# Will this change to a Trainium2 kernel pass its check?

The kernel runs 3 model parts in a row (loftr, wavlm, wan) on the 8 cores of one Trainium2 chip. It is written with Tile and Bass and kept as a source tree under src/, which a build step joins into one file. The check builds it, runs it in the instruction-level simulator with the race detector on, and compares the outputs with a reference. The source before the change passes.

## The change

~~~diff
--- a/src/common/direct.py
+++ b/src/common/direct.py
@@ -7,22 +7,23 @@
     return get_dma_mask_from_physical(physical(arm, src), physical(arm, dst))
 def arrivals(arm, rank, targets):
     return sum(bin(engines(arm, s, rank)).count("1") for s in range(8) if rank in targets(s))
-def send_all(tc, cc, parcels, targets, acquire):
-    got, sent = cc.sems
+def send_all(tc, cc, parcels, targets, outs):
+    *slots, sent = cc.sems
     for arm in tc.SwitchCoreId([mybir.EngineType.Pool], n=NODE):
         rank = arm.logical % 8
         count = 0
-        for to in targets(rank):
-            pa = PhysicalAddress.from_phys(physical(arm, to), node_id=0)
-            mask = engines(arm, rank, to)
-            for dst, src in parcels(rank):
+        for got, (dst, src) in zip(slots, parcels(rank)):
+            for to in targets(rank):
+                pa = PhysicalAddress.from_phys(physical(arm, to), node_id=0)
+                mask = engines(arm, rank, to)
                 cc.remote_dma(dst, src, remote_sem=got, local_sem=sent, pid=pa.pnc, routing_id=pa.rid, dma_engine_mask=mask)
                 count += bin(mask).count("1")
         if count:
             cc.wait_inc(sent, count, acquire_for_writing=[src for _, src in parcels(rank)], block_collective=True)
         else:
-            cc.wait_entry_barrier(synchronizes=acquire)
-        total = arrivals(arm, rank, targets) * len(parcels(rank))
-        if total:
-            cc.wait_inc(got, total, acquire=acquire)
+            cc.wait_entry_barrier(synchronizes=outs)
+        total = arrivals(arm, rank, targets)
+        for got, out in zip(slots, outs):
+            if total:
+                cc.wait_inc(got, total, acquire=[out])
 
--- a/src/common/exchange.py
+++ b/src/common/exchange.py
@@ -47,9 +47,9 @@
         with ExitStack() as stack:
             if self.last is not None:
                 stack.enter_context(tc.issue_after(self.last))
-            self._take(2, stream)
+            self._take(len(outs) + 1, stream)
             cc = stack.enter_context(tc.collective(
-                replica_groups=ALL, shared_outs=outs, sems=2, stream=stream, alternate_barrier_sems=True))
+                replica_groups=ALL, shared_outs=outs, sems=len(outs) + 1, stream=stream, alternate_barrier_sems=True))
             send_all(tc, cc, parcels, targets, outs)
     def finish(self):
         for stream in list(self.open):
--- a/src/common/ffn.py
+++ b/src/common/ffn.py
@@ -39,20 +39,17 @@
         if n % CHUNK == CHUNK - 1:
             act.holds(dst, at=act.n)
             dve.holds(dst, at=dve.n)
-def fold(h, k, *, parts, bias, banks):
-    nc, pe = h.nc, h.pe
-    counts = []
-    for b, bank in enumerate(banks):
-        nc.tensor.matmul(
-            bank[:, 0:384], lhsT=bias, rhs=k["pick64"][0 : bias.shape[0], b * 6 : b * 6 + 6, :], start=True, stop=False,
-            skip_group_check=True,
-        )
-        for c in range(2):
-            for r in range(8):
-                ins = nc.tensor.matmul(
-                    bank[:, c * 192 : c * 192 + 192], lhsT=k["ident"][:, :], rhs=parts[2 * b + c][:, r, :, :], start=False,
-                    stop=r == 7, skip_group_check=True,
-                )
-        counts.append(pe.up(ins))
-    return counts
+def fold(h, k, *, parts, bias, bank, first=0):
+    nc = h.nc
+    nc.tensor.matmul(
+        bank[:, 0:384], lhsT=bias, rhs=k["pick64"][0 : bias.shape[0], first : first + 6, :], start=True, stop=False,
+        skip_group_check=True,
+    )
+    for c, part in enumerate(parts):
+        for r in range(8):
+            ins = nc.tensor.matmul(
+                bank[:, c * 192 : c * 192 + 192], lhsT=k["ident"][:, :], rhs=part[:, r, :, :], start=False, stop=r == 7,
+                skip_group_check=True,
+            )
+    return h.pe.up(ins)
 
--- a/src/schedule.py
+++ b/src/schedule.py
@@ -124,13 +124,15 @@
         y0.store(nc.sync, outs[0][8 * NA :, :], NA, NB)
         y1.store(nc.sync, outs[1][:, :])
     wan.keep_warm(h, k, 10)
-    wan.clear_rows(h, n)
+    x.settle()
     wan.feed_forward(h, k, n)
     x.scatter(*((flat(n[f"n_parts{c}"]), flat(n[f"n_part{c}"])) for c in range(4)))
     wan.finish(h, k, n)
-    x.direct([n["n_yall"][:, :, :]], lambda rank: [(n["n_yall"][:, rank, :], n["n_ynat"][:, :])], lambda rank: [0], "root")
+    yall = [n[f"n_yall{b}"] for b in range(2)]
+    x.direct([y[:, :, :] for y in yall], lambda rank: [(y[:, rank, :], n[f"n_ynat{b}"][:, :]) for b, y in enumerate(yall)],
+             lambda rank: [0], "root")
     x.finish()
-    for half in range(2):
-        dst = outs[2][:, half * 768 : half * 768 + 768].rearrange("(r p) f -> p r f", p=NA)
-        (nc.sync, nc.scalar)[half].dma_start(out=dst, in_=n["n_yall"][half * 64 : half * 64 + 64, :, :])
+    for b, y in enumerate(yall):
+        dst = outs[2][:, b * 768 : b * 768 + 768].rearrange("(r p) f -> p r f", p=NA)
+        (nc.sync, nc.scalar)[b].dma_start(out=dst, in_=y[:, :, :])
 
--- a/src/wan/close.py
+++ b/src/wan/close.py
@@ -11,15 +11,18 @@
     )
 def finish(h, k, t):
     nc, pe, act, dve = h.nc, h.pe, h.act, h.dve
-    done = ffn.fold(h, k, parts=[t[f"n_parts{c}"] for c in range(4)], bias=t["n_bias"][:, 3, :], banks=h.bank[0:2])
-    have = gated(h, t, banks=h.bank[0:2], done=done, gate=GATE2, base=lambda b: t["n_x3"][:, 6 * b : 6 * b + 6, :], out="n_x2")
-    view = h.bank[2][:, 0:384].bitcast(BF16)
+    parts = [t[f"n_parts{c}"] for c in range(4)]
     for b in range(2):
-        act.wait(dve, have[b])
-        pe.wait(act, act.up(nc.scalar.copy(t["n_y"][:, 6 * b : 6 * b + 6, :], t["n_x2"][:, 6 * b : 6 * b + 6, :])))
+        bank, turned = h.bank[b], h.bank[2 + b]
+        done = ffn.fold(h, k, parts=parts[2 * b : 2 * b + 2], bias=t["n_bias"][:, 3, :], bank=bank, first=6 * b)
+        cols = slice(6 * b, 6 * b + 6)
+        (have,) = gated(h, t, banks=[bank], done=[done], gate=GATE2 + 6 * b, base=lambda _, c=cols: t["n_x3"][:, c, :], out="n_x2", at=6 * b)
+        act.wait(dve, have)
+        pe.wait(act, act.up(nc.scalar.copy(t["n_y"][:, cols, :], t["n_x2"][:, cols, :])))
+        view = turned[0:N, 0:384].bitcast(BF16)
         for i in range(6):
-            out = view[b * N : b * N + N, i * 128 : i * 128 + 128]
-            ins = nc.tensor.transpose(out, t["n_y"][:, 6 * b + i, :], k["ident"][:, :])
-    act.wait(pe, pe.up(ins))
-    act.up(nc.scalar.copy(t["n_ynat"][:, :], view))
+            ins = nc.tensor.transpose(view[:, i * 128 : i * 128 + 128], t["n_y"][:, 6 * b + i, :], k["ident"][:, :])
+        act.wait(pe, pe.up(ins))
+        act.up(nc.scalar.copy(t[f"n_ynat{b}"][:, :], view))
+        act.holds(t[f"n_ynat{b}"], at=act.n)
 
--- a/src/wan/layer.py
+++ b/src/wan/layer.py
@@ -86,10 +86,6 @@
     with h.section("wan_zeros"):
         h.pool.up(h.nc.gpsimd.memset(t["n_q2p"][:, :, 1:3, :], 0.0))
         h.pool.holds(t["n_q2p"])
-def clear_rows(h, t):
-    with h.section("wan_clear"):
-        h.pool.up(h.nc.gpsimd.memset(t["n_yall"][:, :, :], 0.0))
-        h.pool.holds(t["n_yall"])
 def token_stages(h, k, t, w):
     with h.section("wan_tokens"):
         x2b = tokens.output(h, k, t, w["w_y"][:, :, :])
@@ -107,6 +103,11 @@
         bias = k["vecs2"][:, B_UP : B_UP + 5]
         x = _names(t, *(f"hg{c}" for c in range(4)))
         have = ffn.up(h, x=x, w=t["n_wup"], bias=bias, hid=t["n_hid"], tiles=UP_TILES, rows=UP_ROWS, banks=h.bank)
+        h.pool.wait(h.act, have[0])
+        for b in range(2):
+            ins = h.nc.gpsimd.memset(t[f"n_yall{b}"][:, :, :], 0.0)
+        h.pool.up(ins)
+        h.pool.holds(*_names(t, "yall0", "yall1"))
         part = _names(t, *(f"part{c}" for c in range(4)))
         ffn.down(h, hid=t["n_hid"], w=t["n_wdown"], part=part, tiles=UP_TILES, rows=UP_ROWS, banks=h.bank, have=have, reuse=UP_TILES)
         h.pe.holds(*x, *_names(t, "wup", "wdown", "hid"), *h.bank)
@@ -115,7 +116,7 @@
 def finish(h, k, t):
     with h.section("wan_finish"):
         close.finish(h, k, t)
-        h.pe.holds(*_names(t, "parts0", "parts1", "parts2", "parts3", "bias", "y"), k["pick64"], k["ident"], *h.bank[0:3])
-        h.act.holds(*_names(t, "x2", "y", "ynat"), *h.bank[0:3])
-        h.dve.holds(*_names(t, "x2", "x3", "mods"), *h.bank[0:3])
+        h.pe.holds(*_names(t, "parts0", "parts1", "parts2", "parts3", "bias", "y"), k["pick64"], k["ident"], *h.bank[0:4])
+        h.act.holds(*_names(t, "x2", "y"), *h.bank[0:4])
+        h.dve.holds(*_names(t, "x2", "x3", "mods"), *h.bank[0:4])
 
--- a/src/wan/plan.py
+++ b/src/wan/plan.py
@@ -67,7 +67,9 @@
     ("n_rs", [128, 64], F32, "AC", 22528),
     ("n_hid", [112, 5, 512], BF16, "WM", 18432),
     ("n_y", [128, 12, 64], BF16, "AC", 0),
-    ("n_ynat", [128, 768], BF16, "AC", 3072),
-    ("n_yall", [128, 8, 768], BF16, "WM", 0),
+    ("n_ynat0", [64, 768], BF16, "AC", 3072),
+    ("n_ynat1", [64, 768], BF16, "AC", 4608),
+    ("n_yall0", [64, 8, 768], BF16, "WM", 0),
+    ("n_yall1", [64, 8, 768], BF16, "AC", 6144),
 ]
 
--- a/src/wan/tokens.py
+++ b/src/wan/tokens.py
@@ -8,11 +8,11 @@
     return bank[:, 0 : 6 * n].rearrange("p (k n) -> p k n", n=n)
 def quarters(t, name):
     return lambda k: t[f"n_w{name}{k // 3}"][:, k % 3, :]
-def gated(h, t, *, banks, done, gate, base, out):
+def gated(h, t, *, banks, done, gate, base, out, at=0):
     nc, dve = h.nc, h.dve
     counts = []
     for b, bank in enumerate(banks):
-        cols = slice(6 * b, 6 * b + 6)
+        cols = slice(at + 6 * b, at + 6 * b + 6)
         dve.wait(h.pe, done[b])
         dve.then(nc.vector.tensor_tensor(
             t[out][:, cols, :], tiles(bank), t["n_mods"][:, gate + 6 * b : gate + 6 * b + 6].unsqueeze(2).to_broadcast([128, 6, N]), ALU.mult))
--- a/src/wavlm/close.py
+++ b/src/wavlm/close.py
@@ -30,7 +30,7 @@
 def finish(h, k, t):
     nc, pe, act, dve = h.nc, h.pe, h.act, h.dve
     bank = h.bank[2]
-    (done,) = ffn.fold(h, k, parts=[t["w_parts0"], t["w_parts1"]], bias=t["w_bias"][:, 4, :], banks=[bank])
+    done = ffn.fold(h, k, parts=[t["w_parts0"], t["w_parts1"]], bias=t["w_bias"][:, 4, :], bank=bank)
     dve.wait(pe, done)
     x2 = dve.up(nc.vector.tensor_tensor(
         t["w_x2"][:, :, :], bank[:, 0:384].rearrange("p (k n) -> p k n", n=N), t["w_n"][:, :, :], ALU.add))
~~~

## Review

The change splits n_yall and n_ynat in halves, moves the memset of n_yall into feed_forward, and gives each output its own semaphore. What does src/schedule.py set up around x.settle, wan.clear_rows and the final collectives?

~~~text
$ cat -n src/schedule.py | sed -n '60,139p'
60	        wavlm_loads.loads(s, w, ins, ("o",))
61	    wavlm.project(h, s, k, w, l["l_y"], l["l_y"][:, :, 0:NA])
62	    window(x, w)
63	    loftr.rows_out(h, k, l)
64	    wan.keep_warm(h, k, 10)
65	    wavlm.vector_table(h, k, w)
66	    wavlm.attention(h, k, w, l["l_y"], l["l_y"][:, :, 0:NA])
67	    with s.block(h, "stream_mod", gate=w["w_vn"], small=[s.late]):
68	        wan_loads.late_small(h, s.late, nc.sync, n, ins)
69	        wan_loads.mod_columns(s, n, ins, 0)
70	        wan_loads.mod_columns(s, n, ins, 1)
71	        wavlm_loads.ffn_loads(s, w, ins)
72	        wan_loads.slot_columns(h, s, n, ins)
73	    x.gather(*((flat(w[f"w_xg{c}"]), flat3(w[f"w_nb{c}"])) for c in range(2)))
74	    wan.cond(h, k, n)
75	    wan.modulation(h, k, n)
76	    x.gather((n["n_modg"][:, :].rearrange("p (r c) -> p r c", r=8), n["n_msend"][:, :]), stream="mod")
77	    y0.send(x, l["l_ynat"], w["w_xg1"][:, :, :, :])
78	    with s.block(h, "stream_cq0", gate=w["w_xg1"]):
79	        wan_loads.square(s, n, ins, "cq", range(0, 2))
80	    wavlm.feed_forward(h, k, w)
81	    x.scatter(*((flat(w[f"w_parts{c}"]), flat(w[f"w_part{c}"])) for c in range(2)))
82	    wan.rope_tables(h, k, n)
83	    wan.spread(h, k, n)
84	    wan.fold(h, n, range(0, 3))
85	    wan.keep_warm(h, k, 8)
86	    with s.block(h, "stream_cq2", gate=w["w_parts1"]):
87	        wan_loads.square(s, n, ins, "cq", range(2, 3))
88	    wavlm.finish(h, k, w)
89	    wan.input_norm(h, k, n, w)
90	    x.gather((flat(n["n_ng"]), flat3(n["n_wn"])))
91	    x.after(n["n_ng"][:, :, :, :])
92	    x.gather((n["n_kv2g"][:, :, :, :, :].rearrange("p t a r c -> p (t a) r c"), flat(n["n_kvs2"], "p t a c -> p (t a) c")),
93	             pattern="R p j c -> S p j R c", stream="quiet")
94	    wan.fold(h, n, range(3, 6))
95	    wan.keep_warm(h, k, 12)
96	    with s.block(h, "stream_cq3", gate=n["n_ng"]):
97	        wan_loads.square(s, n, ins, "cq", range(3, 4))
98	        wan_loads.square(s, n, ins, "o", range(0, 1))
99	    wan.queries_keys(h, k, n)
100	    x.gather((n["n_sg"][:, :], n["n_srow"][:, :]), pattern="R p f -> S (R p) f")
101	    x.settle("quiet")
102	    wan.values_rope(h, k, n)
103	    wan.keep_warm(h, k, 6, bank=5)
104	    with s.block(h, "stream_co", gate=n["n_sg"]):
105	        wan_loads.square(s, n, ins, "o", range(1, 4))
106	        wan_loads.square(s, n, ins, "co", range(0, 1))
107	    wan.self_attention(h, k, n)
108	    x.scatter((flat(n["n_recv"]), flat(n["n_send"])))
109	    wan.normal_keys(h, k, n)
110	    wan.turn_keys(h, k, n)
111	    wan.keep_warm(h, k, 3)
112	    wan.zeros(h, n)
113	    wavlm.rows_out(h, k, w)
114	    with s.block(h, "stream_last", gate=n["n_recv"]):
115	        wan_loads.square(s, n, ins, "co", range(1, 4))
116	    wan.token_stages(h, k, n, w)
117	    with s.block(h, "stream_ffn"):
118	        wan_loads.feed_forward(s, n, ins)
119	    x.gather(*((flat(n[f"n_hg{c}"]), flat3(n[f"n_h3{c}"])) for c in range(4)))
120	    y1.send(x, w["w_ynat"], n["n_hg3"][:, :, :, :])
121	    gate = nc.sync.keepalive_nop([nc.sync.lower_ap(n["n_hg3"][:, :, :, :])])
122	    with tc.issue_after(gate.ins):
123	        y0.store(nc.sync, outs[0][0 : 8 * NA, :], 0, NA)
124	        y0.store(nc.sync, outs[0][8 * NA :, :], NA, NB)
125	        y1.store(nc.sync, outs[1][:, :])
126	    wan.keep_warm(h, k, 10)
127	    wan.clear_rows(h, n)
128	    wan.feed_forward(h, k, n)
129	    x.scatter(*((flat(n[f"n_parts{c}"]), flat(n[f"n_part{c}"])) for c in range(4)))
130	    wan.finish(h, k, n)
131	    x.direct([n["n_yall"][:, :, :]], lambda rank: [(n["n_yall"][:, rank, :], n["n_ynat"][:, :])], lambda rank: [0], "root")
132	    x.finish()
133	    for half in range(2):
134	        dst = outs[2][:, half * 768 : half * 768 + 768].rearrange("(r p) f -> p r f", p=NA)
135	        (nc.sync, nc.scalar)[half].dma_start(out=dst, in_=n["n_yall"][half * 64 : half * 64 + 64, :, :])
~~~

The change adds n_yall1 in region AC at 6144 and n_yall0 in region WM at 0. Which tiles does src/wan/plan.py place in AC and WM, at what offsets?

~~~text
$ cat -n src/wan/plan.py | sed -n '1,75p'
1	from src.common.arena import BF16, F32
2	ROWS = [
3	    ("n_wmod", [128, 12, 1152], BF16, "W1", 36864),
4	    *((f"n_wo{q}", [128, 3, 1536], BF16, "W1", 9216 * q) for q in range(4)),
5	    *((f"n_wcq{q}", [128, 3, 1536], BF16, "W1", 36864 + 9216 * q) for q in range(4)),
6	    *((f"n_wco{q}", [128, 3, 1536], BF16, "W2", 9216 * q) for q in range(4)),
7	    ("n_wup", [128, 12, 560], BF16, "W1", 0),
8	    ("n_wdown", [112, 5, 1536], BF16, "W1", 13440),
9	    *((f"n_hg{c}", [128, 8, 3, 64], BF16, "W1", 36864 + 3072 * c) for c in range(4)),
10	    *((f"n_part{c}", [128, 8, 3, 64], BF16, "W1", 49152 + 3072 * c) for c in range(4)),
11	    *((f"n_parts{c}", [128, 8, 3, 64], BF16, "W1", 61440 + 3072 * c) for c in range(4)),
12	    ("n_raw", [128, 12, 3, 256], BF16, "W1", 0),
13	    ("n_wckv", [128, 12, 384], BF16, "WM", 18432),
14	    ("n_wf", [128, 6, 6, 128], BF16, "WF", 0),
15	    ("n_mem", [128, 2, 1536], BF16, "W2", 36864),
16	    ("n_memT", [128, 12, 256], BF16, "W2", 27648),
17	    ("n_junk", [128, 1536], BF16, "AC", 33472),
18	    ("n_junk32", [128, 2, 3, 128], F32, "W2", 30720),
19	    ("n_kvs2", [128, 2, 2, 192], BF16, "W1", 18432),
20	    ("n_kv2g", [128, 2, 2, 8, 192], BF16, "WM", 0),
21	    ("n_k2T", [128, 12, 256], BF16, "WM", 12288),
22	    ("n_modg", [128, 72], F32, "CK", 15456),
23	    ("n_mods", [128, 72], F32, "CK", 15744),
24	    ("n_sc", [128, 12], BF16, "CK", 16032),
25	    ("n_mod0", [128, 12], BF16, "CK", 16064),
26	    ("n_bslot", [128, 8], F32, "CK", 16096),
27	    ("n_btmp", [128, 6], F32, "CK", 16320),
28	    ("n_msend", [128, 9], F32, "CK", 16160),
29	    ("n_gg", [128, 12], F32, "CK", 16224),
30	    ("n_r2", [128, 2], F32, "CK", 16288),
31	    ("n_bias", [12, 4, 128], BF16, "CK", 7264),
32	    ("n_bckv", [1, 384], BF16, "CK", 5152),
33	    ("n_wn", [128, 6, 64], BF16, "AC", 29888),
34	    ("n_ng", [128, 8, 6, 64], BF16, "W2", 18432),
35	    ("n_csn", [128, 12, 64], BF16, "W1", 64512),
36	    ("n_dup", [128, 12, 128], BF16, "W2", 24576),
37	    ("n_cs", [128, 2, 768], BF16, "WM", 24576),
38	    ("n_kq", [128, 1792], BF16, "AC", 0),
39	    ("n_rot", [128, 1792], BF16, "AC", 3584),
40	    ("n_sqr", [128, 2, 512], BF16, "AC", 7168),
41	    ("n_t1", [128, 2, 512], BF16, "AC", 9216),
42	    ("n_t2", [128, 2, 512], BF16, "AC", 33472),
43	    ("n_rk", [128, 512], F32, "AC", 11264),
44	    ("n_p", [128, 3, 512], BF16, "AC", 13312),
45	    ("n_v", [128, 4, 256], BF16, "AC", 16384),
46	    ("n_pT", [128, 4, 768], BF16, "WM", 18432),
47	    ("n_srow", [1, 1024], BF16, "AC", 25280),
48	    ("n_sg", [8, 1024], BF16, "AC", 31424),
49	    ("n_neg", [128, 6], F32, "AC", 23296),
50	    ("n_tot", [128, 6], F32, "AC", 23328),
51	    ("n_rq", [128, 6], F32, "AC", 23360),
52	    ("n_send", [128, 8, 2, 64], BF16, "AC", 18432),
53	    ("n_recv", [128, 8, 2, 64], BF16, "AC", 20480),
54	    ("n_mixB", [128, 4, 64], BF16, "AC", 22784),
55	    ("n_x2", [128, 12, 64], F32, "W2", 36864),
56	    ("n_x2b", [128, 12, 64], BF16, "W2", 39936),
57	    ("n_x3", [128, 12, 64], F32, "W2", 41472),
58	    ("n_x3b", [128, 12, 64], BF16, "W2", 44544),
59	    ("n_q2p", [128, 6, 4, 64], BF16, "AC", 0),
60	    ("n_p2", [128, 6, 256], BF16, "AC", 3072),
61	    ("n_pT2", [128, 12, 128], BF16, "AC", 6144),
62	    ("n_cmix", [128, 12, 64], BF16, "AC", 9216),
63	    ("n_c", [128, 12, 64], F32, "AC", 10752),
64	    ("n_sq", [128, 12, 64], BF16, "AC", 13824),
65	    ("n_n", [128, 12, 64], BF16, "AC", 15360),
66	    *((f"n_h3{c}", [128, 3, 64], BF16, "AC", 16896 + 384 * c) for c in range(4)),
67	    ("n_rs", [128, 64], F32, "AC", 22528),
68	    ("n_hid", [112, 5, 512], BF16, "WM", 18432),
69	    ("n_y", [128, 12, 64], BF16, "AC", 0),
70	    ("n_ynat", [128, 768], BF16, "AC", 3072),
71	    ("n_yall", [128, 8, 768], BF16, "WM", 0),
72	]
~~~

The change takes len(outs) + 1 semaphores instead of 2 for each direct collective. How does src/common/exchange.py take, settle and finish its streams and semaphores?

~~~text
$ cat -n src/common/exchange.py | sed -n '1,70p'
1	from contextlib import ExitStack
2	from src.common.direct import send_all
3	ALL = [list(range(8))]
4	RING = 8
5	GATHER, SCATTER, ROWS = "R p f -> S p R f", "R p S f -> S p R f", "R (S p) f -> S (R p) f"
6	class Exchange:
7	    def __init__(self, tc):
8	        self.tc, self.last, self.open, self.taken = tc, None, {}, 0
9	    def settle(self, stream=None):
10	        if stream in self.open:
11	            cc, slot, count, sources, _ = self.open.pop(stream)
12	            cc.wait_inc(slot, count, acquire_for_writing=sources, block_collective=True)
13	    def _take(self, slots, stream):
14	        self.settle(stream)
15	        self.taken += slots
16	        for other in [o for o, sends in self.open.items() if self.taken - sends[-1] > RING]:
17	            self.settle(other)
18	    def _sends(self, pairs, stream=None, **how):
19	        tc = self.tc
20	        with ExitStack() as stack:
21	            if self.last is not None:
22	                stack.enter_context(tc.issue_after(self.last))
23	            self._take(len(pairs) + 1, stream)
24	            outs = [dst for dst, _ in pairs]
25	            cc = stack.enter_context(tc.collective(replica_groups=ALL, shared_outs=outs, sems=len(pairs) + 1, stream=stream))
26	            *slots, sent = cc.sems
27	            incs = [
28	                cc.remote_dma_broadcast_einops(dst, src, remote_sem=got, local_sem=sent, **how)
29	                for got, (dst, src) in zip(slots, pairs)
30	            ]
31	            for got, inc, (dst, _) in zip(slots, incs, pairs):
32	                cc.wait_inc(got, inc, acquire=[dst])
33	            own = tc.nc.gpsimd.remote_dma_broadcast_local_sem_inc * len(pairs)
34	            self.open[stream] = (cc, sent, own, [src for _, src in pairs], self.taken - len(pairs) - 1)
35	            self.last = cc.last_trigger.ins
36	    def gather(self, *pairs, pattern=GATHER, stream=None):
37	        self._sends(pairs, stream=stream, repeat=pattern)
38	    def scatter(self, *pairs, pattern=SCATTER):
39	        self._sends(pairs, rearrange=pattern)
40	    def after(self, arrived):
41	        pool = self.tc.nc.gpsimd
42	        with self.tc.issue_after(self.last):
43	            gate = pool.keepalive_nop([pool.lower_ap(arrived)])
44	        self.last = gate.ins
45	    def direct(self, outs, parcels, targets, stream):
46	        tc = self.tc
47	        with ExitStack() as stack:
48	            if self.last is not None:
49	                stack.enter_context(tc.issue_after(self.last))
50	            self._take(2, stream)
51	            cc = stack.enter_context(tc.collective(
52	                replica_groups=ALL, shared_outs=outs, sems=2, stream=stream, alternate_barrier_sems=True))
53	            send_all(tc, cc, parcels, targets, outs)
54	    def finish(self):
55	        for stream in list(self.open):
56	            self.settle(stream)
~~~

The three prints showed n_h3c at AC 16896 to 18432, inside n_yall1's offsets 6144 to 18432 on its 64 partitions, and settle(None) waiting for the sources of that gather. Hazards: AC overlap of n_yall1 with n_h3c and of the n_ynat halves with n_p2; WM overlap of n_yall0 with n_kv2g; lost ordering of the memset; Pool waiting on Activation; semaphore ring count; direct counts. The change uses sections and holds, and src/schedule.py uses block, all without their definitions. Which files of src/common define the section, holds, wait and up methods, and where?

~~~text
$ grep -rnE '^\s*(def|class) |alternate_barrier|tile_critical|\.direct\(' src/common
src/common/warm.py:1:def warm(h, k, bank, count):
src/common/warm.py:6:def filler(h, k, bank):
src/common/warm.py:7:    def fill(count):
src/common/arena.py:4:def region_starts():
src/common/arena.py:11:class Arena:
src/common/arena.py:12:    def __init__(self, nc):
src/common/arena.py:17:    def place(self, name, shape, dtype, region, offset=0):
src/common/arena.py:25:    def plan(self, rows):
src/common/stream.py:4:class Stream:
src/common/stream.py:5:    def __init__(self, tc):
src/common/stream.py:11:    def block(self, h, name, gate=None, small=()):
src/common/stream.py:18:    def load(self, dst, src, holds, engine=None):
src/common/stream.py:27:    def halves(self, key, dst, w, parts=2):
src/common/stream.py:33:def weight_view(w):
src/common/lanes.py:3:class Lane:
src/common/lanes.py:4:    def __init__(self, tc, engine, name):
src/common/lanes.py:6:    def up(self, ins, by=1):
src/common/lanes.py:10:    def then(self, ins):
src/common/lanes.py:13:    def wait(self, lane, count):
src/common/lanes.py:16:    def holds(self, *tensors, at=None):
src/common/lanes.py:18:class Hands:
src/common/lanes.py:19:    def __init__(self, tc):
src/common/lanes.py:29:    def me(self, engine):
src/common/lanes.py:34:    def table(self, name):
src/common/lanes.py:37:    def section(self, name, extra=()):
src/common/lanes.py:42:        with self.tc.tile_critical(name=name, done=done):
src/common/root.py:1:class Rows:
src/common/root.py:2:    def __init__(self, nc, name, rows, dtype):
src/common/root.py:5:    def clear(self, lane, engine, zero):
src/common/root.py:10:    def send(self, x, src, after):
src/common/root.py:12:        x.direct([self.all[:, :, :]], lambda rank: [(self.all[rank, :, :], src[:, :])], lambda rank: [0], "root")
src/common/root.py:13:    def store(self, engine, out, first=0, rows=None):
src/common/consts.py:27:def table_data():
src/common/consts.py:45:def per_core_data():
src/common/consts.py:50:def first(h, k):
src/common/consts.py:53:def selectors(h, k):
src/common/consts.py:55:    def pick(name, n):
src/common/consts.py:60:def rest(h, k):
src/common/vectors.py:3:def load_rows(lane, engine, rows, vectors):
src/common/vectors.py:7:def turn(h, cols, rows, first, count, identity, bank):
(73 lines in all)
~~~

The prints showed that x.direct carries outs, parcels, targets and a stream, and that its semaphores go from 2 to len(outs) + 1. Which lines of src/ call direct, fold( of ffn, gated( or send_all?

~~~text
$ grep -rnE '\.direct\(|ffn\.fold|gated\(|send_all|clear_rows|n_yall|n_ynat|yall|arrivals' src
src/wan/tokens.py:11:def gated(h, t, *, banks, done, gate, base, out):
src/wan/tokens.py:35:    x2 = gated(h, t, banks=h.bank[2:4], done=done, gate=GATE1, base=lambda b: y, out="n_x2")
src/wan/layer.py:89:def clear_rows(h, t):
src/wan/layer.py:91:        h.pool.up(h.nc.gpsimd.memset(t["n_yall"][:, :, :], 0.0))
src/wan/layer.py:92:        h.pool.holds(t["n_yall"])
src/wan/close.py:14:    done = ffn.fold(h, k, parts=[t[f"n_parts{c}"] for c in range(4)], bias=t["n_bias"][:, 3, :], banks=h.bank[0:2])
src/wan/close.py:15:    have = gated(h, t, banks=h.bank[0:2], done=done, gate=GATE2, base=lambda b: t["n_x3"][:, 6 * b : 6 * b + 6, :], out="n_x2")
src/wan/close.py:24:    act.up(nc.scalar.copy(t["n_ynat"][:, :], view))
src/wan/plan.py:70:    ("n_ynat", [128, 768], BF16, "AC", 3072),
src/wan/plan.py:71:    ("n_yall", [128, 8, 768], BF16, "WM", 0),
src/wavlm/close.py:33:    (done,) = ffn.fold(h, k, parts=[t["w_parts0"], t["w_parts1"]], bias=t["w_bias"][:, 4, :], banks=[bank])
src/wavlm/exchange.py:11:    x.direct([kg[:, :, :, :], vn[:, :, :]], parcels, targets, "window")
src/schedule.py:127:    wan.clear_rows(h, n)
src/schedule.py:131:    x.direct([n["n_yall"][:, :, :]], lambda rank: [(n["n_yall"][:, rank, :], n["n_ynat"][:, :])], lambda rank: [0], "root")
src/schedule.py:135:        (nc.sync, nc.scalar)[half].dma_start(out=dst, in_=n["n_yall"][half * 64 : half * 64 + 64, :, :])
src/common/root.py:12:        x.direct([self.all[:, :, :]], lambda rank: [(self.all[rank, :, :], src[:, :])], lambda rank: [0], "root")
src/common/direct.py:8:def arrivals(arm, rank, targets):
src/common/direct.py:10:def send_all(tc, cc, parcels, targets, acquire):
src/common/direct.py:25:        total = arrivals(arm, rank, targets) * len(parcels(rank))
src/common/exchange.py:2:from src.common.direct import send_all
src/common/exchange.py:53:            send_all(tc, cc, parcels, targets, outs)
~~~

The last two prints answered where the definitions lie: src/common/lanes.py from line 3 for Lane and Hands, and src/wavlm/exchange.py line 11 for a caller of direct with two outputs. How do section, holds, wait and up order instructions?

~~~text
$ cat -n src/common/lanes.py | sed -n '1,70p'
1	from contextlib import contextmanager
2	LN_EXP, GELU = "natural_log_exp_and_others", "gelu_apprx_tanh_and_others"
3	class Lane:
4	    def __init__(self, tc, engine, name):
5	        self.e, self.sem, self.n, self.held = engine, tc.alloc_semaphore(name), 0, []
6	    def up(self, ins, by=1):
7	        ins.then_inc(self.sem, by)
8	        self.n += by
9	        return self.n
10	    def then(self, ins):
11	        self.wait(self, self.up(ins))
12	        return self.n
13	    def wait(self, lane, count):
14	        if count:
15	            self.e.wait_ge(lane.sem, count)
16	    def holds(self, *tensors, at=None):
17	        self.held.append((at, [t[:] for t in tensors]))
18	class Hands:
19	    def __init__(self, tc):
20	        self.tc, self.nc = tc, tc.nc
21	        nc = tc.nc
22	        self.pe, self.act, self.dve, self.pool = (
23	            Lane(tc, e, n) for e, n in ((nc.tensor, "pe"), (nc.scalar, "act"), (nc.vector, "dve"), (nc.gpsimd, "pool"))
24	        )
25	        self.sp = Lane(tc, nc.sync, "sp")
26	        self.lanes = [self.pe, self.act, self.dve, self.pool, self.sp]
27	        self._me = {}
28	        self.bank = [nc.alloc_psum_tensor(f"bank{i}", [128, 512]) for i in range(8)]
29	    def me(self, engine):
30	        key = str(engine.engine)
31	        if key not in self._me:
32	            self._me[key] = engine.partition_id()
33	        return self._me[key]
34	    def table(self, name):
35	        self.nc.scalar.preload_act_table_set(name)
36	    @contextmanager
37	    def section(self, name, extra=()):
38	        done = {}
39	        lanes = [*self.lanes, *extra]
40	        for lane in lanes:
41	            lane.n, lane.held = 0, []
42	        with self.tc.tile_critical(name=name, done=done):
43	            yield
44	            for lane in lanes:
45	                assert lane.n or not lane.held, f"{name}: {lane.sem} holds tensors but never counts"
46	                if lane.n:
47	                    done[(lane.sem, lane.n)] = []
48	                for at, tensors in lane.held:
49	                    done.setdefault((lane.sem, at or lane.n), []).extend(tensors)
~~~

The grep of the callers answered that src/wavlm/exchange.py line 11 calls direct with two outputs and the stream window. What are its parcels, its targets and their order against its outputs?

~~~text
$ cat -n src/wavlm/exchange.py | sed -n '1,30p'
1	def window(x, t):
2	    vn, kg = t["w_vn"], t["w_kg"]
3	    def parcels(rank):
4	        i = rank % 4
5	        return [
6	            (kg[:, i, :, :].rearrange("p k n -> p (k n)"), t["w_ks"][:, :, :].rearrange("p k n -> p (k n)")),
7	            (vn[(i % 2) * 64 : (i % 2) * 64 + 64, i // 2, :], t["w_vs"][:, :]),
8	        ]
9	    def targets(rank):
10	        return range(rank // 4 * 4, rank // 4 * 4 + 4)
11	    x.direct([kg[:, :, :, :], vn[:, :, :]], parcels, targets, "window")
~~~

The grep of the callers answered that ffn.fold is called in src/wan/close.py line 14 and src/wavlm/close.py line 33. What do ffn.up and ffn.down in src/common/ffn.py wait for, and what counts does ffn.up return?

~~~text
$ cat -n src/common/ffn.py | sed -n '1,60p'
1	from concourse import mybir
2	ACT = mybir.ActivationFunctionType
3	CHUNK = 3
4	def up(h, *, x, w, bias, hid, tiles, rows, banks):
5	    nc, pe, act = h.nc, h.pe, h.act
6	    counts = []
7	    kt = CHUNK * len(x)
8	    for c, xc in enumerate(x):
9	        for i in range(tiles):
10	            for j in range(CHUNK):
11	                k = CHUNK * c + j
12	                ins = nc.tensor.matmul(
13	                    banks[i][0:rows, :], lhsT=w[:, k, i * rows : (i + 1) * rows], rhs=xc[:, :, j, :], start=k == 0, stop=k == kt - 1
14	                )
15	            if c == len(x) - 1:
16	                act.wait(pe, pe.up(ins))
17	                counts.append(act.up(nc.scalar.activation(
18	                    hid[0:rows, i, :], banks[i][0:rows, :], ACT.Gelu_apprx_tanh, bias=bias[0:rows, i : i + 1])))
19	    return counts
20	def down(h, *, hid, w, part, tiles, rows, banks, have, reuse):
21	    nc, pe, act, dve = h.nc, h.pe, h.act, h.dve
22	    order = [*banks[reuse:], *banks[:reuse]]
23	    out = []
24	    for n in range(CHUNK * len(part)):
25	        bank = order[n % len(order)]
26	        if n >= len(order):
27	            pe.wait(*out[n - len(order)])
28	        for i in range(tiles):
29	            if n == 0:
30	                pe.wait(act, have[i])
31	            ins = nc.tensor.matmul(
32	                bank[:, :], lhsT=w[0:rows, i, n * 128 : (n + 1) * 128], rhs=hid[0:rows, i, :], start=i == 0, stop=i == tiles - 1
33	            )
34	        done = pe.up(ins)
35	        lane, copy = (act, nc.scalar.copy) if n % 2 else (dve, nc.vector.tensor_copy)
36	        lane.wait(pe, done)
37	        dst = part[n // CHUNK]
38	        out.append((lane, lane.up(copy(dst[:, :, n % CHUNK, :], bank[:, :].rearrange("p (s t) -> p s t", s=8)))))
39	        if n % CHUNK == CHUNK - 1:
40	            act.holds(dst, at=act.n)
41	            dve.holds(dst, at=dve.n)
42	def fold(h, k, *, parts, bias, banks):
43	    nc, pe = h.nc, h.pe
44	    counts = []
45	    for b, bank in enumerate(banks):
46	        nc.tensor.matmul(
47	            bank[:, 0:384], lhsT=bias, rhs=k["pick64"][0 : bias.shape[0], b * 6 : b * 6 + 6, :], start=True, stop=False,
48	            skip_group_check=True,
49	        )
50	        for c in range(2):
51	            for r in range(8):
52	                ins = nc.tensor.matmul(
53	                    bank[:, c * 192 : c * 192 + 192], lhsT=k["ident"][:, :], rhs=parts[2 * b + c][:, r, :, :], start=False,
54	                    stop=r == 7, skip_group_check=True,
55	                )
56	        counts.append(pe.up(ins))
57	    return counts
~~~

The grep of the callers answered that gated is defined in src/wan/tokens.py line 11 and used at line 35 with two banks. What does gated do with base and its counts?

~~~text
$ cat -n src/wan/tokens.py | sed -n '1,80p'
1	import math
2	from concourse import mybir
3	from src.common import attend, matmul, norms
4	from src.common.warm import filler
5	from src.wan.config import D, EPS, GATE1, KT, N, SCALE, SCALE2, SHIFT2
6	ALU, ACT = mybir.AluOpType, mybir.ActivationFunctionType
7	def tiles(bank, n=N):
8	    return bank[:, 0 : 6 * n].rearrange("p (k n) -> p k n", n=n)
9	def quarters(t, name):
10	    return lambda k: t[f"n_w{name}{k // 3}"][:, k % 3, :]
11	def gated(h, t, *, banks, done, gate, base, out):
12	    nc, dve = h.nc, h.dve
13	    counts = []
14	    for b, bank in enumerate(banks):
15	        cols = slice(6 * b, 6 * b + 6)
16	        dve.wait(h.pe, done[b])
17	        dve.then(nc.vector.tensor_tensor(
18	            t[out][:, cols, :], tiles(bank), t["n_mods"][:, gate + 6 * b : gate + 6 * b + 6].unsqueeze(2).to_broadcast([128, 6, N]), ALU.mult))
19	        counts.append(dve.up(nc.vector.tensor_tensor(t[out][:, cols, :], t[out][:, cols, :], base(b), ALU.add)))
20	    return counts
21	def halves(wait, counts):
22	    return [lambda c=c: wait(c) for c in counts]
23	def output(h, k, t, y):
24	    nc, pe, act, dve = h.nc, h.pe, h.act, h.dve
25	    recv = t["n_recv"]
26	    pairs = recv[:, :, :, :].rearrange("p (j e) a n -> p j e a n", e=2)
27	    mixB = dve.up(nc.vector.tensor_tensor(t["n_mixB"][:, :, :], pairs[:, :, 0, 1, :], pairs[:, :, 1, 1, :], ALU.add))
28	    def mix(head):
29	        j, i = divmod(head, 3)
30	        return t["n_mixB"][:, j, :] if i == 1 else recv[:, 2 * j + i // 2, 0, :]
31	    done = matmul.square(
32	        h, banks=h.bank[2:4], w=quarters(t, "o"), x=mix, bias=t["n_bias"][:, 0, :], pick=k["pick64"],
33	        ready=[lambda: pe.wait(dve, mixB), lambda: None])
34	    pe.holds(*(t[f"n_wo{q}"] for q in range(4)), t["n_recv"], at=done[1])
35	    x2 = gated(h, t, banks=h.bank[2:4], done=done, gate=GATE1, base=lambda b: y, out="n_x2")
36	    counts = []
37	    for b in range(2):
38	        act.wait(dve, x2[b])
39	        counts.append(act.up(nc.scalar.copy(t["n_x2b"][:, 6 * b : 6 * b + 6, :], t["n_x2"][:, 6 * b : 6 * b + 6, :])))
40	    return counts
41	def queries(h, k, t, x2b):
42	    nc, pe, act, dve = h.nc, h.pe, h.act, h.dve
43	    banks = h.bank[5:7]
44	    done = matmul.square(
45	        h, banks=banks, w=quarters(t, "cq"), x=t["n_x2b"], bias=t["n_bias"][:, 1, :], pick=k["pick64"],
46	        ready=halves(lambda c: pe.wait(act, c), x2b))
47	    pe.holds(*(t[f"n_wcq{q}"] for q in range(4)), at=done[1])
48	    total = h.bank[7][:, 0:N]
49	    for b, bank in enumerate(banks):
50	        act.wait(pe, done[b])
51	        sq = act.up(nc.scalar.activation(t["n_sq"][:, 6 * b : 6 * b + 6, :], tiles(bank), ACT.Square))
52	        pe.wait(act, sq)
53	        for i in range(6):
54	            kk = 6 * b + i
55	            ins = nc.tensor.matmul(total, lhsT=k["ones"][:, :], rhs=t["n_sq"][:, kk, :], start=kk == 0, stop=kk == KT - 1)
56	    act.wait(pe, pe.up(ins))
57	    scale = norms.rsqrt(h, t["n_rs"][:, :], total, 1.0 / D, EPS, factor=math.log(SCALE))
58	    dve.wait(act, scale)
59	    rs = t["n_rs"][:, :].unsqueeze(1).unsqueeze(1).to_broadcast([128, 3, 2, N])
60	    for b, bank in enumerate(banks):
61	        out = t["n_q2p"][:, 3 * b : 3 * b + 3, 0:4:3, :]
62	        ins = nc.vector.tensor_tensor(out, bank[:, 0:384].rearrange("p (a e n) -> p a e n", e=2, n=N), rs, ALU.mult)
63	    return dve.up(ins)
64	def cross(h, k, t, q):
65	    have = []
66	    nc, pe, act, dve = h.nc, h.pe, h.act, h.dve
67	    pe.wait(dve, q)
68	    def score(pair, out):
69	        for hh in range(2):
70	            ins = nc.tensor.matmul(
71	                out, lhsT=t["n_q2p"][:, pair, 2 * hh : 2 * hh + 2, :], rhs=t["n_k2T"][:, 2 * pair + hh, :],
72	                start=hh == 0, stop=hh == 1, skip_group_check=True,
73	            )
74	        return ins
75	    done = attend.weights(
76	        h, k, score=score, banks=h.bank[0:3], p=t["n_p2"], pT=t["n_pT2"], neg=t["n_neg"], total=t["n_tot"], turn_banks=h.bank[3:5]
77	    )
78	    for part in range(2):
79	        bank = h.bank[part]
80	        pe.wait(*done[part])
~~~

The earlier prints left open which other tiles sit in region AC, where n_yall1 takes 6144 to 18432 and the n_ynat halves take 3072 to 6144. Which rows of the plans in src/wavlm use AC or WM?

~~~text
$ grep -rnE '"(AC|WM)", ' src/wavlm
src/wavlm/plan.py:16:    ("w_kg", [128, 4, 6, 64], BF16, "AC", 12288),
src/wavlm/plan.py:17:    ("w_ks", [128, 6, 64], BF16, "AC", 18432),
src/wavlm/plan.py:18:    ("w_neg", [128, 6], F32, "AC", 19200),
src/wavlm/plan.py:19:    ("w_sum", [128, 6], F32, "AC", 19232),
src/wavlm/plan.py:20:    ("w_x1", [128, 6, 64], F32, "AC", 19456),
src/wavlm/plan.py:21:    ("w_x1b", [128, 6, 64], BF16, "AC", 20992),
src/wavlm/plan.py:22:    ("w_rs", [128, 64], F32, "AC", 21760),
src/wavlm/plan.py:23:    ("w_sq", [128, 6, 64], BF16, "AC", 22016),
src/wavlm/plan.py:24:    ("w_p", [128, 6, 256], BF16, "AC", 25280),
src/wavlm/plan.py:25:    ("w_pT", [128, 12, 128], BF16, "AC", 28352),
src/wavlm/plan.py:26:    ("w_c", [128, 6, 64], F32, "AC", 31424),
src/wavlm/plan.py:27:    ("w_n", [128, 6, 64], F32, "AC", 32960),
src/wavlm/plan.py:28:    *((f"w_nb{c}", [128, 3, 64], BF16, "AC", 34496 + 384 * c) for c in range(2)),
src/wavlm/plan.py:29:    ("w_hid", [128, 3, 512], BF16, "AC", 35264),
src/wavlm/plan.py:33:    ("w_x2", [128, 6, 64], F32, "AC", 25280),
src/wavlm/plan.py:34:    ("w_x2b", [128, 6, 64], BF16, "AC", 26816),
src/wavlm/plan.py:35:    ("w_y", [128, 6, 64], BF16, "AC", 27584),
src/wavlm/plan.py:36:    ("w_ynat", [64, 768], BF16, "AC", 28352),
~~~

The prints showed the lane counters, the callers of direct with parcels in the order of their outputs, and w_ynat at AC 28352 and w_kg at 12288. Open: what tile_critical orders at entry. Which pages of docs/ explain its entry and done?

~~~text
$ grep -rnE 'tile_critical|done=' docs
(library or docs, not printed)
~~~

The grep pointed to docs/trainium-docs/programming-models/02-tile.md lines 118 to 160 for critical sections. Under done, what does each engine wait for at entry, and when is a tile listed under a partial count free?

~~~text
$ cat -n docs/trainium-docs/programming-models/02-tile.md | sed -n '116,168p'
(library or docs, not printed)
~~~

The docs print showed that under done each body instruction waits for earlier work on its tensors, that tensors which alloc_sbuf_tensor_at put on common bytes under different names count as aliases, and that a listed semaphore's count at entry is added to the wait_ge calls of the body. The size of the library's ring and the engine of the stream loads were not printed. Does the changed kernel pass?

## Verdict

1. The change splits n_yall and n_ynat, moves the memsets into feed_forward, gives each output its own arrival slot and uses banks 0 to 3 in finish.
2. Memory weighs most: n_yall1 covers AC 6144 to 18432, and n_h3c ends there (16896 + 4 x 384 = 18432). The added x.settle() issues the wait for its gather's sends with acquire_for_writing (src/common/exchange.py lines 9 to 12) before the memsets. Under done=, a body instruction waits for earlier work on its tensors, and at the edges of a body Tile orders accesses to aliases that alloc_sbuf_tensor_at placed under different names (02-tile.md lines 153 to 154). w_ynat at 28352 lies outside.
3. The Pool wait follows ACT's first Gelu, which needs the n_hg arrivals. That gather is traced ahead, so a cycle is unlikely.
4. Counts: each slot gets one parcel per sender, so arrivals without the factor is right; window's parcels follow its outputs.
5. Ring: the final scatter takes 5 slots and direct 3, 8 in all, not above RING. The library's ring size was not seen.
6. finish: PE 4, ACT 4 and DVE 4 increments; n_ynat0 is held at ACT 2, n_ynat1 at ACT 4, each after its copy. Bank 3 is held.
7. No hazard is seen to fire.

Forecast: passes.

## The check

~~~text
tile_stack_loftr_wavlm_wan.py: 40 modules, 2020 lines
Relative error of output 0 in the simulator: 3.018e-03
Relative error of output 1 in the simulator: 8.437e-03
Relative error of output 2 in the simulator: 8.072e-03
1 passed
~~~

## What the pass rests on

The check passed with three errors below 9e-03, so no hazard fired. The safety likely rests on x.settle(), which orders the n_yall1 memset behind the reads of n_h3c by its gather's sends. Which files raise RaceCondition or treat the source reads of a remote send?

~~~text
$ grep -rnE 'RaceCondition|SemaphoreRace|race_detect|source.*read.*local_sem|local_sem.*read.*source' lib/concourse
(library or docs, not printed)
~~~

The passing run leaves the role of x.settle() to be tested. The sources of the n_hg gather are the n_h3c tiles in AC, and the send takes one local slot. What did the check log print on races, settles or drains in the passing run?

~~~text
$ grep -rnE '[Rr]ace|settle|drain|[Ww]arn|passed' check.log
(not printed)
~~~

The log holds no race message, and the grep pointed to lib/concourse/race_detector.pyi line 141 on transfers that descriptors do not prove complete. Does this stub say which ordering the detector asks for between a write and the reads of a send?

~~~text
$ cat -n lib/concourse/race_detector.pyi | sed -n '100,165p'
(library or docs, not printed)
~~~

The stub showed that, in prove_dma_ring_prefix, the completion of a DMA whose increment has not landed also proves the reads registered with SDMA packets up to the given position on each ring listed for it. It did not show a rule for the rest. Does the kernel race once x.settle() is gone ahead of the memset of n_yall1?

x.settle() makes Pool wait until this core's own sends of n_h3c have read their sources, and names those sources for later writes. The memset of n_yall1 covers AC 6144 to 18432 on its 64 partitions, which includes n_h3c at 16896 to 18432 on those partitions. Without it the wait is first placed by _take in the scatter of n_part, traced after the memset. The arrivals behind have[0] show what this core received, not that its own sends to the other cores have finished. The race detector should then report the memset against those sends.

~~~diff
--- a/src/schedule.py
+++ b/src/schedule.py
@@ -124,7 +124,6 @@
         y0.store(nc.sync, outs[0][8 * NA :, :], NA, NB)
         y1.store(nc.sync, outs[1][:, :])
     wan.keep_warm(h, k, 10)
-    x.settle()
     wan.feed_forward(h, k, n)
     x.scatter(*((flat(n[f"n_parts{c}"]), flat(n[f"n_part{c}"])) for c in range(4)))
     wan.finish(h, k, n)
~~~

Data race likely: the kernel should build, and the run should stop with RaceCondition between the gpsimd memset of n_yall1 and the reads of an n_h3c tile by the sends of the n_hg gather.

~~~text
tile_stack_loftr_wavlm_wan.py: 40 modules, 2019 lines
E   concourse.bass_interp.WorkerRaceCondition: Worker process crashed during simulation: 1 (exit code 1), 2 (exit code 1), 3 (exit code 1), 4 (exit code 1), 5 (exit code 1), 6 (exit code 1), 7 (exit code 1), 8 (exit code 1)
E   Worker 1 raised bass_rust.RaceCondition: Single-core race (core 0)
E   WRITE(timed_kernel/n_yall1_275) without proper synchronization with prior op READ(timed_kernel/n_h30_265) that updates collective_5_88 to 112, but this WRITE only waited on collective_5_88 >= 96. The prior op reads the source of core 0's remote-DMA group 32: 8 of 8 directions arrived; core 0 semaphore 123: arrival value 72, this WRITE is ordered after 80; core 7 semaphore 123: arrival value 72, this WRITE is ordered after 64; core 2 semaphore 123: arrival value 72, this WRITE is ordered after 64; core 6 semaphore 123: arrival value 72, this WRITE is ordered after 64; core 5 semaphore 123: arrival value 72, this WRITE is ordered after 64; core 3 semaphore 123: arrival value 72, this WRITE is ordered after 64; core 1 semaphore 123: arrival value 72, this WRITE is ordered after 64; core 4 semaphore 123: arrival value 72, this WRITE is ordered after 64 (semaphore values counted in increments since the start of the program).
E   Prior Instruction I-4709 :  PL RemoteDMABroadcastHostgenTriggerAnt wait:S[monotonic_255]>=R[Pool_monotonic_255_cnt] out=[dt.bfloat16@timed_kernel/n_hg0_199_set:[[1536, 128], [1, 1536]]] in=[dt.bfloat16@timed_kernel/n_h30_265_set:[[192, 128], [1, 192]]] contiguous_bytes=384 remote_sem=123 remote_sem_name=collective_1_88 local_sem_update=SyncUpdate(sync_type='semaphore', id=127, ant_name='collective_5_88', update_mode='sem-add-imm', update_value=16, update_reg=None) src_stride_d=0 src_stride_i=262144 src_stride_j=0 dst_stride_s=384 dst_stride_i=262144 dst_stride_j=0 dim_i=128 dim_j=1 dst_shared=False cce=0 cce_dtype=0 replica_group_size=8 port_peer_only=False  layer=timed_kernel
E   Current Instruction I-5084 :  PL Memset out=[dt.bfloat16@timed_kernel/n_yall1_275_set:[[6144, 64], [1, 6144]]] mode=Const constant=0  update:S[pool]++1 layer=timed_kernel
E   Prior READ AP: PhysicalAccessPattern(ap=[[192, 128], [1, 192]], offset=0, dtype=dt.bfloat16, dynamic_ap_info=None, memref='timed_kernel/n_h30_265', memsetref='timed_kernel/n_h30_265_set', shape_register=None, bass_ap=None)
E   Current WRITE AP: PhysicalAccessPattern(ap=[[6144, 64], [1, 6144]], offset=0, dtype=dt.bfloat16, dynamic_ap_info=None, memref='timed_kernel/n_yall1_275', memsetref='timed_kernel/n_yall1_275_set', shape_register=None, bass_ap=None)
E   Shadow view of prior READ:2119
E   Shadow view of current WRITE:2278
E   Prior Instruction Traceback:
E     File "test_sim_stack_loftr_wavlm_wan.py", line 1161, in test_tile_stack_loftr_wavlm_wan
E       _rtest()
E     File "test_sim_stack_loftr_wavlm_wan.py", line 867, in test_tile_stack_loftr_wavlm_wan
E       _ret = tile_stack_loftr_wavlm_wan_kernel(tc, ins, outs)
E     File "src/main.py:19, in tile_stack_loftr_wavlm_wan_kernel
E       schedule__run(tc, ins, outs)
E     File "src/schedule.py:119, in schedule__run
E       x.gather(*((schedule__flat(n[f"n_hg{c}"]), schedule__flat3(n[f"n_h3{c}"])) for c in range(4)))
E     File "src/common/exchange.py:37, in gather
E       self._sends(pairs, stream=stream, repeat=pattern)
E     File "src/common/exchange.py:28, in _sends
E       cc.remote_dma_broadcast_einops(dst, src, remote_sem=got, local_sem=sent, **how)
E     File "concourse/tile.py", line 989, in remote_dma_broadcast_einops
E     File "concourse/bass.py", line 830, in remote_dma_broadcast_einops
E   Current Instruction Traceback:
E     File "test_sim_stack_loftr_wavlm_wan.py", line 1161, in test_tile_stack_loftr_wavlm_wan
E       _rtest()
E     File "test_sim_stack_loftr_wavlm_wan.py", line 867, in test_tile_stack_loftr_wavlm_wan
E       _ret = tile_stack_loftr_wavlm_wan_kernel(tc, ins, outs)
E     File "src/main.py:19, in tile_stack_loftr_wavlm_wan_kernel
E       schedule__run(tc, ins, outs)
E     File "src/schedule.py:127, in schedule__run
E       wan_layer__feed_forward(h, k, n)
E     File "src/wan/layer.py:108, in wan_layer__feed_forward
E       ins = h.nc.gpsimd.memset(t[f"n_yall{b}"][:, :, :], 0.0)
E   caused by RuntimeError: in instruction I-5084: OpDebugInfo(OpDebugInfoData { op_name: None, tensorizer_id: None, filename: Some("tile_stack_loftr_wavlm_wan.py"), lineno: Some(1486), bass_funcname: Some("wan_layer__feed_forward"), kernel_name: Some("test_tile_stack_loftr_wavlm_wan:timed_kernel"), 
E   (The other workers' errors are in this exception's `raised`, and on stderr.)
1 failed
~~~

## Why

In src/wan/plan.py, n_yall1 takes AC offsets 6144 to 18432, among them those of the n_h3c tiles, sources of the n_hg gather. In src/schedule.py, x.settle() stands ahead of feed_forward and its memsets; in src/common/exchange.py it calls wait_inc on the gather's local slot with block_collective and names these sources in acquire_for_writing. With only that line removed, the run raised RaceCondition: the memset of n_yall1 had waited for collective_5_88 >= 96, while the send reading n_h30 updates it to 112. The runs do not separate these two arguments, nor isolate the new arrival slots or the banks. In these runs, the memset over the send sources held with the sends' wait traced ahead and raced with it traced behind, while the source before the change passed with the later wait, its n_yall lying in WM.

Read before the verdict: src/schedule.py:60-139, src/wan/plan.py:1-75, src/common/exchange.py:1-70, src/common/lanes.py:1-70, src/wavlm/exchange.py:1-30, src/common/ffn.py:1-60, src/wan/tokens.py:1-80, docs/trainium-docs/programming-models/02-tile.md:116-168.
